# Will this change to a Trainium2 kernel pass its check?

The kernel runs 3 model parts in a row (falcon3, mt5d, qwen306) on the 8 cores of one Trainium2 chip. It is written with Tile and Bass and kept as a source tree under src/, which a build step joins into one file. The check builds it, runs it in the instruction-level simulator with the race detector on, and compares the outputs with a reference. The source before the change passes.

## The change

~~~diff
--- a/src/mt5d/ffn.py
+++ b/src/mt5d/ffn.py
@@ -5,7 +5,7 @@
 from src.mt5d.config import DIM, HALVES
 def gain(k, n):
     return k.c.col("mt5d_g_m").unsqueeze(3).to_broadcast([128, 3, 2, n])
-def first(k):
+def first(k, behind):
     p, c = k.m, k.c
     b, u, o = k.bank[1], k.bank[2], k.bank[7]
     split = "p (r m) n -> p r m n"
@@ -19,23 +19,17 @@
     h = k.V.up(k.dve.tensor_tensor(p.l_h[:].rearrange(split, m=2), p.l_x[:].rearrange(split, m=2), gain(k, 16), ALU.mult))
     k.P.wait(sq)
     for i in range(6):
-        mm = k.pe.matmul(k.bank[0][0:16, 0:1], p.l_sq[:, i, :], c.ones[:, 0:1], start=i == 0, stop=i == 5)
-    col = p.small[0:16, 16:17]
-    _, ready = norms.power(k, col, k.bank[0][0:16, 0:1], DIM, k.P.up(mm))
+        mm = k.pe.matmul(k.bank[0][:, 0:16], c.ones[:], p.l_sq[:, i, :], start=i == 0, stop=i == 5)
+    ready = norms.rsqrt(k, p.l_r[:], k.bank[0][:, 0:16], DIM, k.P.up(mm))
+    behind()
     k.P.wait(h, *p.w_in["gate"], *p.w_in["up"])
     for n, w in enumerate(t[:, :, 128 * m:128 * m + 128] for t in (p.gate, p.up) for m in range(2)):
         for j in range(6):
             mm = k.pe.matmul(u[:, 16 * n:16 * n + 16], w[:, j, :], p.l_h[:, j, :], start=n == 0 and j == 0, stop=j == 5, skip_group_check=True)
-    k.A.wait(k.P.up(mm))
-    taken = k.A.up(k.act.copy(p.l_u[:], u[:, 0:64]))
-    k.V.wait(ready)
-    diag = k.V.up(k.dve.tensor_scalar(p.diag[0:16, 0, 0:16], c.ident_f[0:16, 0:16], col, None, ALU.mult))
-    k.P.wait(diag)
-    mm = k.P.up(k.pe.matmul(k.bank[3][:, 0:16], c.ones_f[0:16, :], p.diag[0:16, 0, 0:16], start=True, stop=True))
-    k.V.wait(mm, taken)
+    k.V.wait(k.P.up(mm), ready)
     four = "p (i n) -> p i n"
-    r = k.bank[3][:, 0:16].unsqueeze(1).to_broadcast([128, 4, 16])
-    k.A.wait(k.V.up(k.dve.tensor_tensor(p.l_g[:].rearrange(four, i=4), p.l_u[:].rearrange(four, i=4), r, ALU.mult)))
+    r = p.l_r[:].unsqueeze(1).to_broadcast([128, 4, 16])
+    k.A.wait(k.V.up(k.dve.tensor_tensor(p.l_g[:].rearrange(four, i=4), u[:, 0:64].rearrange(four, i=4), r, ALU.mult)))
     k.V.wait(k.A.up(k.act.activation(p.l_act[:], p.l_g[:, 0:32], ACT.Gelu_apprx_tanh)))
     hid = k.V.up(k.dve.tensor_tensor(p.l_hid[:].rearrange("p m n -> p (m n)"), p.l_act[:], p.l_g[:, 32:64], ALU.mult))
     k.P.wait(hid, *p.w_in["down"])
--- a/src/mt5d/load.py
+++ b/src/mt5d/load.py
@@ -17,11 +17,11 @@
     dst = getattr(k.m, "w" + name)
     src = k.ins["mt5d_w_" + name][:, ds(k.head * 128, 128)].rearrange("(p kt) n -> p kt n", kt=6)
     k.m.w_in["w" + name] = [k.w.load(dst, dst[:], src)]
-def attentions(k):
-    for n in ("q", "k", "v", "cq"):
-        head_columns(k, n)
+def source(k):
     memory(k)
     memory_columns(k, "ck")
     memory_columns(k, "cv")
-    plain(k, "wo", "w_o")
+def heads(k):
+    for n in ("q", "k", "v", "cq"):
+        head_columns(k, n)
 
--- a/src/mt5d/plan.py
+++ b/src/mt5d/plan.py
@@ -1,11 +1,11 @@
 from src.common.arena import BF16, F32
-from src.common.stages import F_DOWN, F_DOWN2, F_FFN, F_FFN2, F_FRONT, M_CO, M_CROSS, M_FFN, M_MID, M_OUT, M_QKV, M_SELF, Q_ATT, Q_FFN, Q_OUT, Q_QKV
+from src.common.stages import F_DOWN, F_DOWN2, F_FFN, F_FFN2, F_FRONT, F_WO2, M_CO, M_CROSS, M_FFN, M_MID, M_OUT, M_QKV, M_SELF, Q_ATT, Q_FFN, Q_OUT, Q_QKV
 class Plan:
     def __init__(self, a):
         self.w_in = {}
-        A = a.region("A", 24, 15)
-        self.mem = A.take("m_mem", [128, 5, 768], BF16, (F_FFN, M_CROSS))
-        self.memT = A.take("m_memT", [128, 6, 640], BF16, (F_DOWN, M_CROSS))
+        C = a.region("C", 16)
+        self.mem = C.take("m_mem", [128, 5, 768], BF16, (F_FRONT, F_WO2))
+        self.memT = C.take("m_memT", [128, 6, 640], BF16, (F_FRONT, F_WO2))
         A = a.region("A", 0, 24)
         self.wo = A.take("m_wo", [128, 6, 768], BF16, (F_FFN, M_CROSS))
         self.wco = A.take("m_wco", [128, 6, 768], BF16, (M_QKV, M_FFN))
@@ -31,7 +31,7 @@
         self.hid = B.take("m_hid", [128, 2, 192], BF16, (M_FFN, Q_FFN))
         self.l_x = B.take("m_l_x", [128, 6, 16], F32, (M_FFN, M_FFN))
         self.l_sq, self.l_h = (B.take("m_l_" + n, [128, 6, 16], BF16, (M_FFN, M_FFN)) for n in ("sq", "h"))
-        self.l_u, self.l_g = (B.take("m_l_" + n, [128, 64], F32, (M_FFN, M_FFN)) for n in "ug")
+        self.l_r, self.l_g = (B.take("m_l_" + n, [128, w], F32, (M_FFN, M_FFN)) for n, w in (("r", 16), ("g", 64)))
         self.l_act = B.take("m_l_act", [128, 32], F32, (M_FFN, M_FFN))
         self.l_hid = B.take("m_l_hid", [128, 2, 16], BF16, (M_FFN, M_FFN))
         self.g = [B.take(f"m_g{i}", [128, 2, 192], F32, (M_FFN, Q_FFN)) for i in range(2)]
--- a/src/qwen306/plan.py
+++ b/src/qwen306/plan.py
@@ -1,12 +1,12 @@
 from src.common.arena import BF16, F32
-from src.common.stages import F_FFN2, M_CO, M_FFN, M_OUT, Q_ATT, Q_FFN, Q_OUT, Q_QKV
+from src.common.stages import F_FFN2, M_CO, M_FFN, M_OUT, M_SELF, Q_ATT, Q_FFN, Q_OUT, Q_QKV
 class Plan:
     def __init__(self, a):
         self.w_in = {}
         B = a.region("B1")
         self.v_past = B.take("q_v_past", [128, 16, 4, 128], BF16, (F_FFN2 + 1, Q_ATT))
         self.k_rows = B.take("q_k_rows", [128, 16, 4, 128], BF16, (F_FFN2 + 1, Q_QKV))
-        self.kT = a.region("A", 24).take("q_kT", [128, 16, 512], BF16, (M_CO, Q_ATT))
+        self.kT = a.region("A", 24).take("q_kT", [128, 16, 512], BF16, (M_SELF, Q_ATT))
         C = a.region("C")
         self.gate, self.up = (C.take("q_" + n, [128, 8, 384], BF16, (M_FFN, Q_FFN)) for n in ("gate", "up"))
         self.sum1 = a.region("X").take("q_sum1", [128, 8, 128], BF16, (M_CO, Q_OUT))
--- a/src/schedule.py
+++ b/src/schedule.py
@@ -27,7 +27,7 @@
         k.sp_rank = k.sp.partition_id()
         k.head = k.sp_rank % m_config.ACTIVE
         load.wo(k)
-        load.gate_up(k, 0, "gate")
+        m_load.source(k)
         k.c.make_rest(k)
         front.run(k)
     attention.send(k, 0)
@@ -37,18 +37,21 @@
     with Section(k):
         k.c.turn_cols(k, k.bank[6])
         front.own_x(k)
-        warm(k, 4, 11)
+        memory.turn(k, range(5), (0, 4, 7, 2, 5))
     for t in range(2):
         with Section(k):
             if t == 0:
                 k.w.hold_sent(p.mix[1])
+                load.gate_up(k, 0, "gate")
                 load.gate_up(k, 0, "up", 0, 1)
             wo.run(k, t)
         wo.send(k, t)
     with Section(k):
         wo.squares(k)
         wo.residual(k)
-        warm(k, 4, 14)
+        memory.keys(k, (4, 7))
+        memory.values(k, 3, 0, 4, k.A, k.act.copy)
+        memory.values(k, 6, 4, 5, k.V, k.dve.tensor_copy)
     wo.send_squares(k)
     wo.send_residual(k)
     with Section(k):
@@ -64,7 +67,9 @@
         ffn.finish(k, lambda: tables(k, SILU))
         down.first(k)
         down.product(k, (4, 5))
-        m_load.attentions(k)
+        m_load.heads(k)
+        load.down(k, 1, 4)
+        m_load.plain(k, "wo", "w_o")
     down.send(k)
 def mt5d(k):
     p = k.m
@@ -72,20 +77,19 @@
         qkv.gained(k, ("wq", "wk", "wv"), "mt5d_g_a")
         qkv.gained(k, ("wcq",), "mt5d_g_c")
         down.others(k, 6)
+        down.product(k, (6,))
     with Section(k):
         tables(k, LN_EXP)
         p.norm.square(p.y0[:], reduce.add_up(k, 0, 4))
-        memory.turn(k, (0, 1), (7, 0))
+        down.product(k, (8,), by_dve=True)
     qkv.send(k)
     with Section(k):
         k.w.hold(p.norm.factors(k.bank[5]))
-        load.down(k, 1, 4)
-        memory.turn(k, (2, 3, 4), (1, 2, 3))
+        q_load.keys(k, 0, 8)
+        down.product(k, (9,))
     qkv.send_factors(k)
     with Section(k):
-        memory.keys(k, (4, 7))
-        memory.values(k, 6, 0, 4, k.A, k.act.copy)
-        memory.values(k, 2, 4, 5, k.V, k.dve.tensor_copy)
+        down.product(k, (7, 10))
     with Section(k):
         m_attention.run(k)
         k.w.hold(p.mix_in)
@@ -93,10 +97,11 @@
         m_load.paired(k, "gate", "w_gate")
         m_load.paired(k, "up", "w_up")
         m_load.plain(k, "down", "w_down")
-        q_load.keys(k, 0, 8)
+        load.down(k, 2, 4)
     m_attention.send(k, 0)
     with Section(k):
-        down.product(k, (6, 7, 8, 9))
+        k.turner.run(k, 10, (0, 1, 2, 3))
+        down.product(k, (11,))
         reduce.copy(k)
         q_attention.zeros(k)
         q_qkv.gains(k)
@@ -105,15 +110,14 @@
         k.w.hold(p.mix_in)
         q_load.front(k, "q")
         q_load.front(k, "kv")
-        load.down(k, 2, 4)
+        q_load.values(k, 0, 2)
     m_attention.send(k, 1)
     with Section(k):
-        tables(k, GELU)
-        down.product(k, (10, 11))
         k.turner.run(k, 6, (4, 5, 6))
+        down.product(k, (12, 13))
     with Section(k):
-        k.w.hold(m_ffn.first(k))
-        q_load.values(k, 0, 8)
+        k.w.hold(m_ffn.first(k, lambda: tables(k, GELU)))
+        q_load.values(k, 2, 8)
     m_ffn.send_next(k)
     with Section(k):
         m_ffn.stream(k, (4, 5, 6), 0, 3)
@@ -125,7 +129,6 @@
     with Section(k):
         tables(k, LN_EXP)
         q_load.rest(k)
-        k.turner.run(k, 10, (0, 1, 2))
     with Section(k):
         q_qkv.take_x(k, 4)
         warm(k, 7, 4)
@@ -140,7 +143,7 @@
     with Section(k):
         k.w.hold_sent(p.part[0])
         q_load.plain(k, "down", "w_down")
-        down.product(k, (12, 13, 14, 15))
+        down.product(k, (14, 15))
     down.send_rest(k, 160, 368)
     with Section(k):
         m_reduce.run(k, (4, 5))
~~~

## Review

Nothing of the source has been read yet; the diff moves m_mem and m_memT to region C, starts q_kT earlier, and reorders loads. What does src/schedule.py order before the change, section by section?

~~~text
$ cat -n src/schedule.py | sed -n '1,80p'
1	from src.common.consts import Consts
2	from src.common.exchange import Exchange
3	from src.common.kernel import Kernel
4	from src.common.lines import Section
5	from src.common.norms import Columns
6	from src.common.warm import warm
7	from src.falcon3 import attention, down, ffn, front, load, plan, reduce, wo
8	from src.mt5d import attention as m_attention, config as m_config, cross, ffn as m_ffn, load as m_load, memory, plan as m_plan, qkv, reduce as m_reduce
9	from src.qwen306 import attention as q_attention, cache, config as q_config, ffn as q_ffn, load as q_load, plan as q_plan, qkv as q_qkv
10	LN_EXP, SILU, GELU = "natural_log_exp_and_others", "silu_and_others", "gelu_apprx_tanh_and_others"
11	def tables(k, name):
12	    k.act.preload_act_table_set(name)
13	def falcon3(k):
14	    p = k.f
15	    with Section(k):
16	        tables(k, LN_EXP)
17	        k.w.depth = 6
18	        load.x(k)
19	        k.c.make(k)
20	        load.gain(k)
21	        load.turn_rows(k)
22	        k.c.load(k)
23	        k.rank = k.pool.partition_id()
24	        load.own_x(k)
25	        k.c.load_core(k)
26	        load.qkv(k)
27	        k.sp_rank = k.sp.partition_id()
28	        k.head = k.sp_rank % m_config.ACTIVE
29	        load.wo(k)
30	        load.gate_up(k, 0, "gate")
31	        k.c.make_rest(k)
32	        front.run(k)
33	    attention.send(k, 0)
34	    with Section(k):
35	        attention.second(k)
36	    attention.send(k, 1)
37	    with Section(k):
38	        k.c.turn_cols(k, k.bank[6])
39	        front.own_x(k)
40	        warm(k, 4, 11)
41	    for t in range(2):
42	        with Section(k):
43	            if t == 0:
44	                k.w.hold_sent(p.mix[1])
45	                load.gate_up(k, 0, "up", 0, 1)
46	            wo.run(k, t)
47	        wo.send(k, t)
48	    with Section(k):
49	        wo.squares(k)
50	        wo.residual(k)
51	        warm(k, 4, 14)
52	    wo.send_squares(k)
53	    wo.send_residual(k)
54	    with Section(k):
55	        k.w.hold_sent(p.x1g[1])
56	        k.w.depth = 4
57	        load.gate_up(k, 0, "up", 1, 2)
58	        load.gate_up(k, 1)
59	        ffn.start(k)
60	        for group in (2, 3):
61	            load.gate_up(k, group)
62	        load.down(k, 0, 4)
63	        k.w.depth = 6
64	        ffn.finish(k, lambda: tables(k, SILU))
65	        down.first(k)
66	        down.product(k, (4, 5))
67	        m_load.attentions(k)
68	    down.send(k)
69	def mt5d(k):
70	    p = k.m
71	    with Section(k):
72	        qkv.gained(k, ("wq", "wk", "wv"), "mt5d_g_a")
73	        qkv.gained(k, ("wcq",), "mt5d_g_c")
74	        down.others(k, 6)
75	    with Section(k):
76	        tables(k, LN_EXP)
77	        p.norm.square(p.y0[:], reduce.add_up(k, 0, 4))
78	        memory.turn(k, (0, 1), (7, 0))
79	    qkv.send(k)
80	    with Section(k):
~~~

Lines 1 to 80 showed falcon3 whole and the start of mt5d, where memory.turn follows reduce.add_up. What follows from line 80, and where are the transfers of the third model placed?

~~~text
$ cat -n src/schedule.py | sed -n '80,159p'
80	    with Section(k):
81	        k.w.hold(p.norm.factors(k.bank[5]))
82	        load.down(k, 1, 4)
83	        memory.turn(k, (2, 3, 4), (1, 2, 3))
84	    qkv.send_factors(k)
85	    with Section(k):
86	        memory.keys(k, (4, 7))
87	        memory.values(k, 6, 0, 4, k.A, k.act.copy)
88	        memory.values(k, 2, 4, 5, k.V, k.dve.tensor_copy)
89	    with Section(k):
90	        m_attention.run(k)
91	        k.w.hold(p.mix_in)
92	        m_load.plain(k, "wco", "w_co")
93	        m_load.paired(k, "gate", "w_gate")
94	        m_load.paired(k, "up", "w_up")
95	        m_load.plain(k, "down", "w_down")
96	        q_load.keys(k, 0, 8)
97	    m_attention.send(k, 0)
98	    with Section(k):
99	        down.product(k, (6, 7, 8, 9))
100	        reduce.copy(k)
101	        q_attention.zeros(k)
102	        q_qkv.gains(k)
103	    with Section(k):
104	        cross.run(k)
105	        k.w.hold(p.mix_in)
106	        q_load.front(k, "q")
107	        q_load.front(k, "kv")
108	        load.down(k, 2, 4)
109	    m_attention.send(k, 1)
110	    with Section(k):
111	        tables(k, GELU)
112	        down.product(k, (10, 11))
113	        k.turner.run(k, 6, (4, 5, 6))
114	    with Section(k):
115	        k.w.hold(m_ffn.first(k))
116	        q_load.values(k, 0, 8)
117	    m_ffn.send_next(k)
118	    with Section(k):
119	        m_ffn.stream(k, (4, 5, 6), 0, 3)
120	        m_ffn.rest(k, (4, 5, 6))
121	    m_ffn.send(k)
122	    down.send_rest(k, 0, 160)
123	def qwen306(k):
124	    p = k.q
125	    with Section(k):
126	        tables(k, LN_EXP)
127	        q_load.rest(k)
128	        k.turner.run(k, 10, (0, 1, 2))
129	    with Section(k):
130	        q_qkv.take_x(k, 4)
131	        warm(k, 7, 4)
132	        q_qkv.run(k, 4, 5, 6, 3)
133	        warm(k, 7, 5)
134	        q_attention.scores(k, 4, 5, 6)
135	        warm(k, 7, 7)
136	        q_attention.turned(k, 4, 5, 6)
137	        q_attention.mixed(k, 4)
138	        q_ffn.parts(k, p.wo, p.mix, 2, 2, p.part[0], p.mix_in, p.w_in["wo"])
139	    q_ffn.send(k, p.sum1, p.part[0])
140	    with Section(k):
141	        k.w.hold_sent(p.part[0])
142	        q_load.plain(k, "down", "w_down")
143	        down.product(k, (12, 13, 14, 15))
144	    down.send_rest(k, 160, 368)
145	    with Section(k):
146	        m_reduce.run(k, (4, 5))
147	    y1_in = m_reduce.send(k)
148	    with Section(k):
149	        p.x_in = q_ffn.total(k, p.sum1, 5, p.x, p.x0)
150	        p.norm.begin(p.x[:], "qwen306_g_m", p.x_in, p.h)
151	        warm(k, 7, 3)
152	        factor = p.norm.factors(k.bank[6])
153	        tables(k, SILU)
154	    with Section(k):
155	        hid = q_ffn.hidden(k, factor, 0)
156	    with Section(k):
157	        q_ffn.parts(k, p.down, p.hid, 3, 2, p.part[1], hid, p.w_in["down"])
158	        warm(k, 7, 8)
159	    sum2_in = k.x.to_first(p.sum2[:], lambda r: p.sum2[:, r, :], p.part[1][:])
~~~

The placement rules of the arena are still unknown. How does src/common/arena.py give offsets and what does it do about overlapping stages?

~~~text
$ cat -n src/common/arena.py | sed -n '1,80p'
1	from concourse import mybir
2	KIB = 1024
3	REGIONS = {"K": 7, "A": 48, "B0": 32, "B1": 32, "C": 32, "D": 15, "E": 18, "S": 21, "X": 2.5}
4	F32, BF16 = mybir.dt.float32, mybir.dt.bfloat16
5	SIZE = {F32: 4, BF16: 2}
6	def row_bytes(shape, dtype):
7	    size = SIZE[dtype]
8	    for n in shape[1:]:
9	        size *= n
10	    return size
11	class Arena:
12	    def __init__(self, nc):
13	        self.nc, self.total = nc, int(sum(REGIONS.values()) * KIB)
14	        self.base = -(-nc._sbuf_addr_for_side(None) // 32) * 32
15	        self.slab = nc.alloc_sbuf_tensor("slab", [128, self.total], mybir.dt.uint8)
16	        self.taken, self.constants = [], set()
17	        self.bank = [nc.alloc_psum_tensor(f"bank{i}", [128, 512], F32) for i in range(8)]
18	        self.tensors = {b.name: b for b in self.bank}
19	    def place(self, name, shape, dtype, at, live):
20	        end = at + row_bytes(shape, dtype)
21	        assert at % 32 == 0 and end <= self.total, (name, at, end)
22	        for other, lo, hi, span in self.taken:
23	            apart = at >= hi or end <= lo or live[0] > span[1] or span[0] > live[1]
24	            assert apart, f"{name} {at}..{end} {live} meets {other} {lo}..{hi} {span}"
25	        self.taken.append((name, at, end, live))
26	        t = self.nc.alloc_sbuf_tensor_at(name, list(shape), dtype, offset=self.base + at)
27	        self.tensors[t.name] = t
28	        return t
29	    def region(self, name, at=0.0, size=None):
30	        names = list(REGIONS)
31	        start = int(sum(REGIONS[n] for n in names[:names.index(name)]) * KIB)
32	        end = start + int(REGIONS[name] * KIB)
33	        at = start + int(at * KIB)
34	        return Region(self, at, end if size is None else at + int(size * KIB))
35	class Region:
36	    def __init__(self, arena, at, end):
37	        self.arena, self.at, self.end = arena, at, end
38	    def take(self, name, shape, dtype, live):
39	        t = self.arena.place(name, shape, dtype, self.at, live)
40	        self.at += -(-row_bytes(shape, dtype) // 32) * 32
41	        assert self.at <= self.end, f"{name}: region over by {self.at - self.end}"
42	        return t
~~~

Stage numbers are not known yet. What order do the names in src/common/stages.py have?

~~~text
$ cat -n src/common/stages.py | sed -n '1,40p'
1	F_FRONT, F_ATT, F_WO, F_WO2, F_FFN, F_FFN2, F_DOWN, F_DOWN2 = range(8)
2	M_QKV, M_SELF, M_MID, M_CROSS, M_CO, M_FFN, M_OUT = range(8, 15)
3	Q_QKV, Q_ATT, Q_WO, Q_FFN, Q_OUT = range(15, 20)
4	END = 20
~~~

src/common/arena.py line 23 refuses overlapping bytes only where declared stages meet, and src/common/stages.py gives F_FRONT to M_OUT as 0 to 14. Hazard one: m_mem and m_memT in region C at 16 KiB. Which falcon3 tiles live in regions A, B1 and C, and until which stage?

~~~text
$ cat -n src/falcon3/plan.py | sed -n '1,75p'
1	from src.common.arena import BF16, F32
2	from src.falcon3.config import DOWN
3	from src.common.stages import F_ATT, F_DOWN, F_FFN, F_FFN2, F_FRONT, F_WO, F_WO2, M_CO, M_FFN, M_MID, M_OUT, M_QKV, M_SELF, Q_FFN, Q_OUT
4	EARLY = (F_FRONT, F_FRONT)
5	class Plan:
6	    def __init__(self, a):
7	        self.ffn_in = {}
8	        A = a.region("A")
9	        self.x_rows = A.take("f_x_rows", [128, 2, 2048], BF16, EARLY)
10	        self.xT = A.take("f_xT", [128, 16, 256], BF16, EARLY)
11	        self.wq, self.wk, self.wv = (A.take(f"f_w{n}", [128, 16, 256], BF16, EARLY) for n in "qkv")
12	        self.wo = A.take("f_wo", [128, 16, 256], BF16, (F_FRONT, F_WO2))
13	        B = a.region("B0"), a.region("B1")
14	        self.gate, self.up = ([r.take(f"f_{n}{g}", [128, 4, 1024], BF16, (F_FRONT, F_FFN)) for g in range(4)] for r, n in zip(B, ("gate", "up")))
15	        C = a.region("C")
16	        self.down_in = [[], [], []]
17	        self.down = [C.take(f"f_down{i}", [128, 8, 128 * (DOWN[i + 1] - DOWN[i])], BF16, (F_FFN, M_CO)) for i in range(3)]
18	        self.x_gained = a.region("C").take("f_x_gained", [128, 2, 256], F32, (F_FRONT, F_WO2))
19	        E = a.region("E")
20	        self.mix_all = [E.take(f"f_mix_all{t}", [128, 8, 256], BF16, (F_ATT, F_WO2)) for t in range(2)]
21	        self.x1_all = [E.take(f"f_x1_all{t}", [128, 8, 256], BF16, (F_WO, F_FFN2)) for t in range(2)]
22	        self.x1_own = E.take("f_x1_own", [128, 8, 64], BF16, (F_WO2, Q_FFN))
23	        self.ssq_all = E.take("f_ssq_all", [8, 256], F32, (F_WO, F_FFN))
24	        self.part_in = [a.region(r, at).take(f"f_part_in{i}", [128, 8, n], BF16, live) for i, (r, at, n, live) in enumerate((
25	            ("E", 0, 144, (F_DOWN, M_QKV)), ("A", 40, 368, (M_CO, Q_FFN))))]
26	        self.part = [a.region("E", 8 + 2.25 * i).take(f"f_part{i}", [128, 8, n], BF16, (F_DOWN, last)) for i, (n, last) in enumerate((
27	            (144, M_SELF), (368, Q_FFN)))]
28	        self.junk = a.region("E", 8).take("f_junk", [128, 2048], BF16, EARLY)
29	        S = a.region("S", 0, 8)
30	        self.q, self.k, self.v = (S.take(f"f_{n}", [128, 2, 256], BF16, (F_FRONT, F_ATT)) for n in "qkv")
31	        self.mix = [S.take(f"f_mix{t}", [128, 256], BF16, (F_ATT, F_WO2)) for t in range(2)]
32	        self.x_ownT = S.take("f_x_ownT", [128, 2, 256], BF16, (F_FRONT, F_WO2))
33	        self.rbc = S.take("f_rbc", [128, 256], F32, (F_FRONT, F_FFN2))
34	        self.small = S.take("f_small", [128, 16], F32, (F_FRONT, F_FFN))
35	        F = a.region("S", 8, 9)
36	        self.t1, self.t2 = (F.take(f"f_t{i}", [128, 2, 256], F32, EARLY) for i in (1, 2))
37	        self.tables = F.take("f_tables", [128, 2, 256], F32, EARLY)
38	        self.cos_rows, self.sin_rows = (F.take(f"f_{n}_rows", [128, 2, 128], BF16, EARLY) for n in ("cos", "sin"))
39	        self.diag = F.take("f_diag", [128, 2, 128], F32, EARLY)
40	        self.gain, self.gain_raw = F.take("f_gain", [128, 16], F32, EARLY), F.take("f_gain_raw", [128, 16], BF16, EARLY)
41	        W = a.region("S", 8, 8)
42	        self.x1f = [W.take(f"f_x1f{t}", [128, 2, 128], F32, (F_WO, F_FFN)) for t in range(2)]
43	        self.x1g = [W.take(f"f_x1g{t}", [128, 256], BF16, (F_WO, F_FFN)) for t in range(2)]
44	        self.sq = [W.take(f"f_sq{t}", [128, 256], BF16, (F_WO, F_WO2)) for t in range(2)]
45	        self.x1b = W.take("f_x1b", [128, 8, 64], BF16, (F_WO, F_FFN))
46	        self.ssq = W.take("f_ssq", [1, 256], F32, (F_WO, F_FFN))
47	        self.diag2 = W.take("f_diag2", [128, 2, 128], F32, (F_WO, F_FFN))
48	        T = a.region("S", 17, 4)
49	        self.p = [T.take(f"f_p{t}", [128, 256], BF16, (F_ATT, F_ATT)) for t in range(2)]
50	        self.pT = [T.take(f"f_pT{t}", [128, 2, 128], BF16, (F_ATT, F_ATT)) for t in range(2)]
51	        self.plain = a.region("S", 20).take("f_plain", [128, 2, 256], BF16, EARLY)
52	        self.x_own = a.region("S", 19).take("f_x_own", [128, 2, 256], BF16, (F_FRONT, F_ATT))
53	        self.hid = a.region("S", 0).take("f_hid", [128, 8, 256], BF16, (F_FFN, M_CO))
54	        self.act = [a.region("S", 4 + 3 * t).take(f"f_act{t}", [128, 256], F32, (F_FFN, F_FFN2)) for t in range(2)]
55	        self.glu = [a.region("S", 16 + 2 * t).take(f"f_glu{t}", [128, 2, 256], F32, (F_FFN, F_FFN2)) for t in range(2)]
56	        Y = a.region("S", 8, 5)
57	        self.y0T = Y.take("f_y0T", [128, 16, 32], BF16, (F_DOWN, Q_OUT))
58	        self.y0r = Y.take("f_y0r", [32, 2048], BF16, (M_OUT, Q_OUT))
~~~

The falcon3 plan showed f_down in region C from F_FFN, f_x_gained at its start, and A 0 to 48 KiB used early; m_mem and m_memT take C 16 to 31 KiB (two tiles of 7680 bytes). Hazards: the load into f_down may overtake memory readers there; q_kT from M_SELF may meet mt5d tiles. Which mt5d tiles lie in A, C and D?

~~~text
$ cat -n src/mt5d/plan.py | sed -n '1,70p'
1	from src.common.arena import BF16, F32
2	from src.common.stages import F_DOWN, F_DOWN2, F_FFN, F_FFN2, F_FRONT, M_CO, M_CROSS, M_FFN, M_MID, M_OUT, M_QKV, M_SELF, Q_ATT, Q_FFN, Q_OUT, Q_QKV
3	class Plan:
4	    def __init__(self, a):
5	        self.w_in = {}
6	        A = a.region("A", 24, 15)
7	        self.mem = A.take("m_mem", [128, 5, 768], BF16, (F_FFN, M_CROSS))
8	        self.memT = A.take("m_memT", [128, 6, 640], BF16, (F_DOWN, M_CROSS))
9	        A = a.region("A", 0, 24)
10	        self.wo = A.take("m_wo", [128, 6, 768], BF16, (F_FFN, M_CROSS))
11	        self.wco = A.take("m_wco", [128, 6, 768], BF16, (M_QKV, M_FFN))
12	        self.x = A.take("m_x", [128, 6, 192], F32, (M_MID, Q_FFN))
13	        self.sq = a.region("A", 45.75).take("m_sq", [128, 6, 192], BF16, (M_MID, M_FFN))
14	        self.h = a.region("E", 8).take("m_h", [128, 6, 192], BF16, (M_MID, Q_FFN))
15	        D = a.region("D")
16	        for n in ("wck", "wcv", "wq", "wk", "wv", "wcq"):
17	            setattr(self, n, D.take("m_" + n, [128, 6, 128], BF16, (F_FRONT, M_CROSS)))
18	        self.ck = D.take("m_ck", [128, 640], BF16, (F_FRONT, M_CROSS))
19	        self.cv = D.take("m_cv", [128, 5, 128], BF16, (F_FRONT, M_CROSS))
20	        B = a.region("B0")
21	        self.gate = B.take("m_gate", [128, 6, 256], BF16, (F_FFN2, Q_FFN))
22	        self.up = B.take("m_up", [128, 6, 256], BF16, (F_FFN2, Q_FFN))
23	        self.down = B.take("m_down", [128, 2, 768], BF16, (F_FFN2, Q_FFN))
24	        self.y0_all = B.take("m_y0_all", [128, 8, 144], BF16, (M_QKV, M_CROSS))
25	        self.r_all = B.take("m_r_all", [128, 8, 24], F32, (M_QKV, M_FFN))
26	        self.mix_all = [t.take(f"m_mix_all{i}", [128, 8, 192], BF16, (M_SELF, M_FFN)) for i, t in enumerate((B, D))]
27	        self.part_in = B.take("m_part_in", [128, 8, 144], BF16, (M_FFN, Q_OUT))
28	        self.next_in = B.take("m_next_in", [128, 8, 96], BF16, (M_FFN, Q_QKV))
29	        self.part = B.take("m_part", [128, 8, 6, 24], BF16, (M_SELF, Q_OUT))
30	        self.next = B.take("m_next", [128, 6, 16], BF16, (M_FFN, Q_ATT))
31	        self.hid = B.take("m_hid", [128, 2, 192], BF16, (M_FFN, Q_FFN))
32	        self.l_x = B.take("m_l_x", [128, 6, 16], F32, (M_FFN, M_FFN))
33	        self.l_sq, self.l_h = (B.take("m_l_" + n, [128, 6, 16], BF16, (M_FFN, M_FFN)) for n in ("sq", "h"))
34	        self.l_u, self.l_g = (B.take("m_l_" + n, [128, 64], F32, (M_FFN, M_FFN)) for n in "ug")
35	        self.l_act = B.take("m_l_act", [128, 32], F32, (M_FFN, M_FFN))
36	        self.l_hid = B.take("m_l_hid", [128, 2, 16], BF16, (M_FFN, M_FFN))
37	        self.g = [B.take(f"m_g{i}", [128, 2, 192], F32, (M_FFN, Q_FFN)) for i in range(2)]
38	        self.act = [B.take(f"m_act{i}", [128, 192], F32, (M_FFN, Q_FFN)) for i in range(2)]
39	        S = a.region("S", 4, 4)
40	        live = (F_DOWN2, Q_FFN)
41	        self.y0 = S.take("m_y0", [128, 6, 24], BF16, live)
42	        self.ysq = S.take("m_ysq", [128, 6, 24], BF16, live)
43	        self.r = S.take("m_r", [128, 24], F32, live)
44	        self.small = S.take("m_small", [128, 24], F32, live)
45	        self.qk = S.take("m_qk", [128, 2, 192], BF16, live)
46	        self.mix = S.take("m_mix", [128, 192], BF16, live)
47	        self.inv = S.take("m_inv", [128, 192], F32, live)
48	        self.memT_in, self.cv_in = [], []
49	        S = a.region("S", 13, 8)
50	        self.vT = S.take("m_vT", [128, 192], BF16, (M_QKV, M_SELF))
51	        self.v = S.take("m_v", [128, 2, 128], BF16, (M_QKV, M_SELF))
52	        self.p = [S.take(f"m_p{g}", [128, n], BF16, (M_SELF, M_SELF)) for g, n in enumerate((128, 128, 192))]
53	        self.pT = [S.take(f"m_pT{g}", [128, n, 128], BF16, (M_SELF, M_SELF)) for g, n in enumerate((1, 1, 2))]
54	        S = a.region("S", 13, 8)
55	        self.cp = [S.take(f"m_cp{g}", [128, 640], BF16, (M_CROSS, M_CROSS)) for g in range(3)]
56	        self.cpT = [S.take(f"m_cpT{g}", [128, 5, 128], BF16, (M_CROSS, M_CROSS)) for g in range(3)]
57	        S = a.region("S", 16, 5)
58	        self.diag = S.take("m_diag", [128, 2, 128], F32, (M_FFN, M_OUT))
59	        self.y1T = S.take("m_y1T", [128, 6, 24], BF16, (M_OUT, Q_OUT))
60	        self.y1r = S.take("m_y1r", [24, 768], BF16, (M_OUT, Q_OUT))
~~~

The mt5d plan put m_mem and m_memT at A 24 to 39 KiB through M_CROSS before the change. Beside it, the rules that order an access against earlier ones are unknown. What do wait and up do in src/common/lines.py?

~~~text
$ cat -n src/common/lines.py | sed -n '1,80p'
1	class Counter:
2	    def __init__(self, k, name):
3	        self.k, self.sem, self.n, self.base, self.clocks = k, k.tc.alloc_semaphore(name), 0, 0, {}
4	        k.counters.append(self)
5	    def up(self, ins, by=1, line=None):
6	        ins.then_inc(self.sem, by)
7	        self.n += by
8	        self.clocks[self.n] = dict(line.seen)
9	        return self, self.n
10	def implies(mark, other):
11	    (who, n), (c, m) = mark, other
12	    return n >= m if who is c else who.clocks[n].get(c, 0) >= m
13	class Line(Counter):
14	    def __init__(self, k, eng, name):
15	        super().__init__(k, name)
16	        self.eng, self.seen, self.name, self.open = eng, {}, name, set()
17	    def up(self, ins):
18	        mark = super().up(ins, 1, self)
19	        for touched in self.open:
20	            self.k.section.touch(mark, *touched)
21	        self.open = set()
22	        return mark
23	    def wait(self, *marks):
24	        for m in marks:
25	            if m is None:
26	                continue
27	            who, n = m
28	            if n > who.base and n > self.seen.get(who, 0):
29	                self.eng.wait_ge(who.sem, n - who.base)
30	                for c, v in (*who.clocks[n].items(), (who, n)):
31	                    self.seen[c] = max(v, self.seen.get(c, 0))
32	class Engine:
33	    def __init__(self, line):
34	        self.line = line
35	    def __getattr__(self, name):
36	        method, line = getattr(self.line.eng, name), self.line
37	        def call(*args, **kw):
38	            named = (("out" if i == 0 else "", a) for i, a in enumerate(args))
39	            for key, a in (*named, *kw.items()):
40	                if hasattr(a, "tensor"):
41	                    line.open.add((a.tensor.name, key in ("out", "accum_out")))
42	            return method(*args, **kw)
43	        return call
44	class Section:
45	    def __init__(self, k):
46	        self.k, self.done, self.last = k, {}, {}
47	    def __enter__(self):
48	        for c in self.k.counters:
49	            c.base = c.n
50	        self.body = self.k.tc.tile_critical(done=self.done)
51	        self.body.__enter__()
52	        self.k.section = self
53	        return self
54	    def touch(self, mark, name, writes):
55	        who, n = mark
56	        self.last.setdefault((name, writes), {})[who] = n
57	    def marks(self, name):
58	        found = dict(self.last.get((name, True), {}))
59	        if not (found and name in self.k.arena.constants):
60	            for who, n in self.last.get((name, False), {}).items():
61	                found[who] = max(n, found.get(who, 0))
62	        found = list(found.items())
63	        return [m for m in found if not any(implies(o, m) for o in found if o is not m)]
64	    def __exit__(self, *exc):
65	        if exc[0] is None:
66	            for c in self.k.counters:
67	                if c.n > c.base:
68	                    self.done[c.sem, c.n - c.base] = []
69	                assert not getattr(c, "open", None), f"{c.name}: no mark behind the uses of {c.open}"
70	            for name in dict.fromkeys(name for name, _ in self.last):
71	                for who, n in self.marks(name):
72	                    self.done.setdefault((who.sem, n - who.base), []).append(self.k.arena.tensors[name][:])
73	        self.k.section = None
74	        return self.body.__exit__(*exc)
~~~

src/common/lines.py sets each counter's base to its current count at a section start and hands marks to tile_critical. The down products are reordered across seven sections. Which banks, waits and state do product, first and others in src/falcon3/down.py use?

~~~text
$ cat -n src/falcon3/down.py | sed -n '1,75p'
1	from src.common.tokens import pairs
2	from src.falcon3.config import DOWN, MT5
3	def move(k, i, b, full, by_dve=False):
4	    p = k.f
5	    line, copy = (k.V, k.dve.tensor_copy) if i % 2 or by_dve else (k.A, k.act.copy)
6	    line.wait(full)
7	    for at, n in ((0, 24), (24, 8)) if i >= MT5 else ((0, 24),):
8	        src = b[:, 8 * at:8 * at + 8 * n].rearrange("p (s n) -> p s n", s=8)
9	        last = copy(p.part[1][:, :, 32 * (i - MT5) + at:32 * (i - MT5) + at + n] if i >= MT5 else p.part[0][:, :, 24 * i:24 * i + 24], src)
10	    p.bank_free[i % 4] = line.up(last)
11	def matmul(k, i, j):
12	    p, n = k.f, 256 if i >= MT5 else 192
13	    part = next(g for g in range(3) if i < DOWN[g + 1])
14	    k.P.wait(p.hid_in[j], p.down_in[part][j])
15	    return k.pe.matmul(k.bank[i % 4][:, 0:n], p.down[part][:, j, pairs(i - DOWN[part])], p.hid[:, j, 0:n], start=j == 0, stop=j == 7)
16	def others(k, bank):
17	    p, b = k.f, k.bank[bank]
18	    for i in range(MT5):
19	        for j in range(8):
20	            mm = k.pe.matmul(b[:, 64 * i:64 * i + 64], p.down[0][:, j, pairs(i)], p.hid[:, j, 192:256], start=i == 0 and j == 0, stop=j == 7,
21	                             skip_group_check=True)
22	    k.A.wait(k.P.up(mm))
23	    out = p.part[1][:, :, 320:368].rearrange("p s (i n) -> p s i n", i=MT5)
24	    k.A.up(k.act.copy(out, b[:, 0:384].rearrange("p (i s n) -> p s i n", i=MT5, s=8)))
25	def first(k):
26	    p = k.f
27	    k.P.wait(*(p.bank_free[i] for i in range(4)))
28	    for j in range(8):
29	        for i in range(4):
30	            mm = matmul(k, i, j)
31	            if j == 7:
32	                move(k, i, k.bank[i], k.P.up(mm))
33	def product(k, tiles, by_dve=False):
34	    p = k.f
35	    for i in tiles:
36	        k.P.wait(p.bank_free[i % 4])
37	        for j in range(8):
38	            mm = matmul(k, i, j)
39	        move(k, i, k.bank[i % 4], k.P.up(mm), by_dve)
40	def send(k):
41	    k.x.scatter(k.f.part_in[0][:], k.f.part[0][:], "R p S f -> S p R f")
42	def send_rest(k, lo, hi):
43	    k.x.scatter(k.f.part_in[1][:, :, lo:hi], k.f.part[1][:, :, lo:hi], "R p S f -> S p R f")
~~~

product at src/falcon3/down.py line 36 waits bank_free alone. The turner now runs in banks 0 to 3 directly before product 11, whose bank is 3. What does src/qwen306/cache.py wait for?

~~~text
$ cat -n src/qwen306/cache.py | sed -n '1,60p'
1	from src.common.arena import BF16
2	class Turner:
3	    def __init__(self, k):
4	        self.next = 0
5	    def run(self, k, count, banks):
6	        p, free = k.q, {}
7	        for i in range(count):
8	            b, bank = self.next, banks[i % len(banks)]
9	            self.next += 1
10	            ps = k.bank[bank].bitcast(BF16)
11	            k.P.wait(free.get(bank), p.w_in["k_rows"][b // 2])
12	            for t in range(4):
13	                full = k.pe.transpose(ps[:, 128 * t:128 * t + 128], p.k_rows[:, b, t, :], k.c.ident[:])
14	            line, copy = (k.A, k.act.copy) if b % 5 in (1, 3) else (k.V, k.dve.tensor_copy)
15	            line.wait(k.P.up(full))
16	            free[bank] = line.up(copy(p.kT[:, b, :], ps[:, 0:512]))
17	        return list(free.values())
~~~

In src/qwen306/cache.py the turner never writes bank_free; block 7 (7 % 5 = 2) goes to bank 3 with its copy on DVE. Which DOWN splits decide whether products 6 to 11 find their part loaded?

~~~text
$ grep -rnE . src/falcon3/config.py
1:EPS = 1e-6
2:DIM = 2048
3:SCALE = 0.0625
4:OUT = 16
5:MT5 = 6
6:DOWN = (0, 6, 12, 16)
~~~

Is a race on PSUM between a PE write and a DVE read described in docs/ as reported by the detector?

~~~text
$ grep -rnE 'race detector|[Rr]ace.*PSUM|PSUM.*[Rr]ace' docs
(library or docs, not printed)
~~~

docs/ file memories/02-psum.md says that the race detector reports unordered accesses of two engines to the same PSUM bank and the same 32-partition quadrant of it, whatever their bytes. DOWN is (0, 6, 12, 16), so product 11 uses part 1, loaded earlier. Bank 3 decides: turner block 7 is copied by DVE; product 11 waits only on an earlier section's mark. Does the check report that pair?

## Verdict

1. The change moves m_mem and m_memT to C 16 to 31 KiB, starts q_kT at M_SELF, and regroups loads, turns and down products. Stages are apart: m_mem ends at F_WO2, f_down starts at F_FFN; m_wo to m_x use A below 24 KiB (plans, arena.py 22 to 24).
2. Products 6 to 11 read part 1 (DOWN), loaded in an earlier section.
3. Before, the turner (0, 1, 2) stood in a section without down products, and product 11 followed product 10 in banks 2 and 3, each with its own bank_free.
4. Now turner.run(k, 10, (0, 1, 2, 3)) stands directly before product(11) in one section. Block 7 goes to bank 3; 7 % 5 = 2 gives its copy to DVE (cache.py 14 to 16). Blocks 8 and 9 make PE wait for copies of blocks 4 and 5 only.
5. Product 11 uses bank 11 % 4 = 3. It waits for bank_free[3] of product 7, set in an earlier section, which lines.py 28 skips. The turner never sets bank_free.
6. PE therefore writes bank 3 with no wait for DVE's read of block 7: an unordered pair. Still open: how Tile orders sections (its body was not read), and the banks of attention and exchange; these weigh less.

Forecast: data race.

## The check

~~~text
tile_stack_falcon3_mt5d_qwen306.py: 41 modules, 1854 lines
E   concourse.bass_interp.WorkerRaceCondition: Worker process crashed during simulation: 1 (exit code 1), 2 (exit code 1), 3 (exit code 1), 4 (exit code 1), 5 (exit code 1), 6 (exit code 1), 7 (exit code 1), 8 (exit code 1)
E   Worker 1 raised bass_rust.PsumBankConflict: PSUM bank conflict (core 0): PE WRITE(bank3) and the earlier DVE READ(bank3) both use PSUM bank 3, partitions 0-31, and nothing orders them: the earlier instruction is DVE instruction #106 and engine PE is only synchronized with DVE instructions through #105. Two engines may not access one 2048-byte PSUM bank within the same 32-partition quadrant at the same time, reads included and whether or not their bytes overlap (here partitions 0-127 on DVE and 0-127 on PE): the bank is one single-ported RAM per partition and the hardware does not arbitrate. On trn2 the NEFF runs to completion and NRT reports TRAINIUM_NC_ERROR_TYPE_PSUM_COLLISION (NRT_EXEC_COMPLETED_WITH_ERR, code 1004), a colliding read can return corrupted data and a colliding Activation or DVE write is mostly dropped; measured for every pairing of a PE write, an Activation read or write and a DVE read or write in one block, clean across quadrants and across banks. Order the two with a semaphore wait, or put them on different banks. (neuron-cc's scheduler fences such pairs, in a
E   Prior Instruction I-2068 : DVE TensorCopy wait:S[act]>=50 out=[dt.bfloat16@timed_kernel/q_kT_239_set+3584:[[8192, 128], [1, 512]]] in=[dt.bfloat16@bank3_set:[[1024, 128], [1, 512]]]  update:S[dve]++1 layer=timed_kernel
E   Current Instruction I-2083 :  PE Matmult out=[dt.float32@bank3_set:[[512, 128], [1, 256]]] in=[dt.bfloat16@timed_kernel/f_hid_168_set:[[2048, 128], [1, 256]], dt.bfloat16@timed_kernel/f_down1_123_set+513:[[6144, 128], [2, 128]]] start_tensor_calc=True stop_tensor_calc=False tile_size=(128, 128) tile_position=(0, 0)  layer=timed_kernel
E   Prior READ AP: PhysicalAccessPattern(ap=[[1024, 128], [1, 512]], offset=0, dtype=dt.bfloat16, dynamic_ap_info=None, memref='bank3', memsetref='bank3_set', shape_register=None, bass_ap=None)
E   Current WRITE AP: PhysicalAccessPattern(ap=[[512, 128], [1, 256]], offset=0, dtype=dt.float32, dynamic_ap_info=None, memref='bank3', memsetref='bank3_set', shape_register=None, bass_ap=None)
E   Prior Instruction Traceback:
E     File "test_sim_stack_falcon3_mt5d_qwen306.py", line 1161, in test_tile_stack_falcon3_mt5d_qwen306
E       _rtest()
E     File "test_sim_stack_falcon3_mt5d_qwen306.py", line 867, in test_tile_stack_falcon3_mt5d_qwen306
E       _ret = tile_stack_falcon3_mt5d_qwen306_kernel(tc, ins, outs)
E     File "src/main.py:6, in tile_stack_falcon3_mt5d_qwen306_kernel
E       schedule__run(tc, ins, outs)
E     File "src/schedule.py:186, in schedule__run
E       schedule__mt5d(k)
E     File "src/schedule.py:103, in schedule__mt5d
E       k.turner.run(k, 10, (0, 1, 2, 3))
E     File "src/qwen306/cache.py:16, in run
E       free[bank] = line.up(copy(p.kT[:, b, :], ps[:, 0:512]))
E     File "src/common/lines.py:42, in call
E       return method(*args, **kw)
E   Current Instruction Traceback:
E     File "test_sim_stack_falcon3_mt5d_qwen306.py", line 1161, in test_tile_stack_falcon3_mt5d_qwen306
E       _rtest()
E     File "test_sim_stack_falcon3_mt5d_qwen306.py", line 867, in test_tile_stack_falcon3_mt5d_qwen306
E       _ret = tile_stack_falcon3_mt5d_qwen306_kernel(tc, ins, outs)
E     File "src/main.py:6, in tile_stack_falcon3_mt5d_qwen306_kernel
E       schedule__run(tc, ins, outs)
E     File "src/schedule.py:186, in schedule__run
E       schedule__mt5d(k)
E     File "src/schedule.py:104, in schedule__mt5d
E       falcon3_down__product(k, (11,))
E     File "src/falcon3/down.py:38, in falcon3_down__product
E       mm = falcon3_down__matmul(k, i, j)
E     File "src/falcon3/down.py:15, in falcon3_down__matmul
E       return k.pe.matmul(k.bank[i % 4][:, 0:n], p.down[part][:, j, common_tokens__pairs(i - falcon3_config__DOWN[part])], p.hid[:, j, 0:n], start=j == 0, stop=j == 7)
E     File "src/common/lines.py:42, in call
E       return method(*args, **kw)
E   (The other workers' errors are in this exception's `raised`, and on stderr.)
1 failed
~~~

## Finding the cause

The check answered yes: PE's write of bank 3 meets DVE's read of bank 3, where q_kT offset 3584 (7 times 512) is block 7. Turner.run returns its copy marks per bank in order 0, 1, 2, 3. Does a PE wait on the mark of bank 3 ahead of product 11 order the pair, and does another fault follow?

PsumBankConflict on bank 3: the earlier access is the DVE copy at src/qwen306/cache.py line 16 into q_kT at element 3584, which is block 7; the later one is the first matmul of product 11 (src/falcon3/down.py line 15, i % 4 = 3). The change put k.turner.run(k, 10, (0, 1, 2, 3)) and down.product(k, (11,)) in one section at src/schedule.py lines 103 and 104. Product 11 waits for bank_free[3], a mark that product 7 left in an earlier section and that src/common/lines.py line 28 skips. The turner leaves its marks in a local dict. Its last PE wait, for block 9 in bank 1, reaches the copy of block 5, so the copy of block 7 stays unordered with PE.

~~~diff
--- a/src/schedule.py
+++ b/src/schedule.py
@@ -100,7 +100,8 @@
         load.down(k, 2, 4)
     m_attention.send(k, 0)
     with Section(k):
-        k.turner.run(k, 10, (0, 1, 2, 3))
+        turned = k.turner.run(k, 10, (0, 1, 2, 3))
+        k.P.wait(turned[3])
         down.product(k, (11,))
         reduce.copy(k)
         q_attention.zeros(k)
~~~

The conflict on bank 3 should disappear, because PE waits for the DVE copy of block 7 before product 11. The kernel likely passes; the ordering of sections by Tile and the banks of attention, which were not read, are the remaining doubt.

~~~text
tile_stack_falcon3_mt5d_qwen306.py: 41 modules, 1855 lines
Relative error of output 0 in the simulator: 4.505e-03
Relative error of output 1 in the simulator: 7.476e-03
Relative error of output 2 in the simulator: 7.299e-03
1 passed
~~~

## Why

In src/schedule.py the change put k.turner.run(k, 10, (0, 1, 2, 3)) directly before down.product(k, (11,)) in one section. DVE copies block 7 of the turner out of bank 3 into q_kT, and product 11 writes bank 3 from PE. Its wait on bank_free[3] named product 7 in an earlier section, so src/common/lines.py line 28 skipped it, and the turner never sets bank_free. The check raised PsumBankConflict: PE was synchronized with DVE through #105, the copy being #106. With k.P.wait(turned[3]) added between the two, the check passed.

Bank 3, shared by turner and product within one section, failed behind bank_free alone and held behind the turner's own copy mark; before the change, the section that held both gave them different banks: 4, 5, 6 against 2, 3.

Read before the verdict: src/schedule.py:1-80, src/schedule.py:80-159, src/common/arena.py:1-80, src/common/stages.py:1-40, src/falcon3/plan.py:1-75, src/mt5d/plan.py:1-70, src/common/lines.py:1-80, src/falcon3/down.py:1-75, src/qwen306/cache.py:1-60.
